# Will this change to a Trainium2 kernel pass its check?

The kernel runs 3 model parts in a row (gte, moonl, ernie) on the 8 cores of one Trainium2 chip. It is written with Tile and Bass and kept as a source tree under src/, which a build step joins into one file. The check builds it, runs it in the instruction-level simulator with the race detector on, and compares the outputs with a reference. The source before the change passes.

## The change

~~~diff
--- a/src/common/exchange.py
+++ b/src/common/exchange.py
@@ -1,10 +1,13 @@
 from src.common.kit import CORES
+from src.common.order import wait_for
 GROUPS = [list(range(CORES))]
-def exchange(kit, moves, lane="a"):
+def exchange(kit, moves, lane="a", behind=None):
     with kit.tc.collective(replica_groups=GROUPS, shared_outs=[m[1] for m in moves], sems=len(moves), stream=lane) as cc:
         incs = []
         for (kind, out, src, pattern, sizes), sem in zip(moves, cc.sems):
             incs.append(cc.remote_dma_broadcast_einops(out, src, remote_sem=sem, sizes=sizes, **{kind: pattern}))
+            if behind:
+                wait_for(kit, cc.triggers[-1], kit.marks[behind])
         for (_, out, _, _, _), sem, inc in zip(moves, cc.sems, incs):
             cc.wait_inc(sem, inc, acquire=[out])
 def gather(out, src):
--- a/src/gte/finish.py
+++ b/src/gte/finish.py
@@ -1,7 +1,6 @@
 from src.common.exchange import exchange, gather
 from src.common.ffn import add_shares
 from src.common.kit import Alu
-from src.common.order import wait_for
 from src.common.transpose import columns_to_rows
 from src.gte.config import SPAN, SPANS
 from src.gte.output import norm
@@ -11,11 +10,10 @@
         ps = add_shares(kit, f"gte_finish{s}", 6 + s, kit.sb(f"gte_recv{s}")[:])
         kit.nc.vector.tensor_tensor(out=x, in0=ps[:].rearrange("p (t n) -> p t n", n=SPAN), in1=x1, op=Alu.add)
         norm(kit, y, None, x, s, "gte_g_m", "gte_b_m")
+def rows(kit):
+    columns_to_rows(kit, kit.sb("gte_y_tok")[:], kit.sb("gte_y")[:], 3)
 def send(kit):
-    rows = kit.sb("gte_y_tok")
-    (copy,) = columns_to_rows(kit, rows[:], kit.sb("gte_y")[:], 3)
-    wait_for(kit, copy, kit.marks["moonl_queries"])
     every = kit.sb("gte_y_all")
-    exchange(kit, [gather(every[:], rows[:])], "out")
+    exchange(kit, [gather(every[:], kit.sb("gte_y_tok")[:])], "out", behind="moonl_queries")
     kit.nc.sync.dma_start(out=kit.outs[0][:, :].rearrange("(i r) d -> i r d", r=8), in_=every[:])
 
--- a/src/gte/load.py
+++ b/src/gte/load.py
@@ -37,21 +37,23 @@
         ps = kit.ps(6 + c, [P, 8, TOKENS], BF16)
         for s in range(8):
             nc.tensor.transpose(ps[:, s, :], rep[:, c, s, :], kit.mats["ident"][:TOKENS, :TOKENS])
-        copy(out[:, c, :], ps[:].rearrange("p s i -> p (s i)"))
-    nc.scalar.copy(kit.sb("gte_cs_own")[:], out[:, :, bass.ds(kit.half_act * QUERIES, QUERIES)])
+        copy(out[:, c, :].rearrange("p (i s) -> p i s", s=8), ps[:].rearrange("p s i -> p i s"))
+        nc.scalar.copy(kit.sb("gte_cs_own")[:, c, :].rearrange("p (s i) -> p s i", s=4), ps[:, bass.ds(kit.half_act * 4, 4), :])
 def bias_columns(kit):
     ps = kit.ps(7, [P, 4], BF16)
     kit.nc.tensor.transpose(ps[:], kit.sb("gte_bias_rows")[:], kit.mats["ident"][:4, :4])
     kit.nc.vector.tensor_copy(kit.sb("gte_bias")[:], ps[:])
 def columns(kit, tile):
-    nc, rows = kit.nc, kit.sb(f"gte_rows{tile}")
+    nc, rows, cols = kit.nc, kit.sb(f"gte_rows{tile}"), kit.sb("gte_cols")
     ps = kit.ps(tile % 2, [P, TILES, P], BF16)
     for k in range(TILES):
         nc.tensor.transpose(ps[:, k, :], rows[:].rearrange("t (p k) -> t k p", k=TILES)[:, k, :], kit.mats["ident"])
-    copy = nc.scalar.copy if tile % 2 else nc.vector.tensor_copy
-    out = kit.sb("gte_cols")[:].rearrange("p k (s i) -> p k s i", s=8)
-    for k in range(0, TILES, 3):
-        copy(out[:, k : k + 3, :, 16 * tile : 16 * tile + 16], ps[:, k : k + 3, :].rearrange("p k (i s) -> p k s i", s=8))
+    for k, copy in ((0, nc.vector.tensor_copy), (3, nc.scalar.copy)):
+        copy(cols[:, k : k + 3, tile * P : (tile + 1) * P], ps[:, k : k + 3, :])
+def half_columns(kit, tile):
+    src = kit.sb("gte_cols")[:, :, tile * P : (tile + 1) * P].rearrange("p k (i s) -> p k s i", s=8)
+    out = kit.sb("gte_cols_own")[:].rearrange("p k (s i) -> p k s i", s=4)[:, :, :, 16 * tile : 16 * tile + 16]
+    kit.nc.scalar.copy(out, src[:, :, bass.ds(kit.half_act * 4, 4), :])
 def own_columns(kit):
     nc, bias, w, x = kit.nc, kit.sb("gte_bias_v"), (kit.sb("gte_w_o"), kit.sb("gte_w_o_rest")), kit.sb("gte_x")
     ps = kit.ps(3, [P, 2, GROUPS], BF16)
--- a/src/gte/plan.py
+++ b/src/gte/plan.py
@@ -1,5 +1,5 @@
 from src.common.kit import BF16, F32, P
-from src.common.stages import G_ATT, G_END, G_FFN, G_OUT, G_QKV, LOAD, M_ATT, M_OUT
+from src.common.stages import G_ATT, G_END, G_FFN, G_OUT, G_QKV, LOAD, M_OUT, M_QKV
 from src.gte.config import ALL, COLS, GROUPS, HEADS, KEY_TILES, QUERIES, SPAN, SPANS, TILES, TOKENS, WIDTH
 def bufs(buf):
     weights = [buf(f"gte_w_{w}", (P, TILES, COLS), BF16, LOAD, G_ATT) for w in ("k", "q", "v")]
@@ -17,7 +17,7 @@
         ]
     return weights + spans + [
         *(buf(f"gte_rows{tile}", (P, WIDTH), BF16, LOAD, G_QKV) for tile in range(KEY_TILES)),
-        buf("gte_cols", (P, TILES, ALL), BF16, LOAD, G_ATT),
+        buf("gte_cols", (P, TILES, ALL), BF16, LOAD, G_QKV),
         buf("gte_x_tok", (TOKENS, WIDTH), BF16, LOAD, G_ATT),
         buf("gte_x", (P, TILES, TOKENS), BF16, G_ATT, G_OUT),
         buf("gte_cs_tok", (TOKENS, 2, 8, 32), BF16, LOAD, G_QKV),
@@ -30,8 +30,9 @@
         buf("gte_bias_v", (P, 2, GROUPS), BF16, G_ATT, G_ATT),
         buf("gte_x_plus", (P, TILES, TOKENS), F32, G_ATT, G_OUT),
         buf("gte_half", (P, 2), F32, LOAD, G_ATT),
-        buf("gte_raw0", (P, 1, QUERIES), BF16, G_QKV, G_QKV),
-        buf("gte_raw1", (P, 1, QUERIES), BF16, G_QKV, G_QKV),
+        *(buf(f"gte_raw_k{i}", (P, 2, P), BF16, G_QKV, G_QKV) for i in range(2)),
+        *(buf(f"gte_raw_q{i}", (P, 1, QUERIES), BF16, G_QKV, G_QKV) for i in range(2)),
+        buf("gte_cols_own", (P, TILES, QUERIES), BF16, G_QKV, G_QKV),
         buf("gte_k", (P, 2, ALL), BF16, G_QKV, G_ATT),
         buf("gte_v", (P, KEY_TILES, COLS), BF16, G_QKV, G_ATT),
         buf("gte_q", (P, HEADS, QUERIES), BF16, LOAD, G_ATT),
@@ -50,7 +51,7 @@
         buf("gte_x1", (P, TILES, TOKENS), F32, G_OUT, G_END),
         buf("gte_sum2", (P, TILES, TOKENS), F32, G_FFN, G_END),
         buf("gte_y", (P, TILES, TOKENS), BF16, G_END, M_OUT),
-        buf("gte_y_tok", (TOKENS, WIDTH), BF16, M_ATT, M_OUT),
-        buf("gte_y_all", (TOKENS, 8, WIDTH), BF16, M_ATT, M_OUT),
+        buf("gte_y_tok", (TOKENS, WIDTH), BF16, M_QKV, M_OUT),
+        buf("gte_y_all", (TOKENS, 8, WIDTH), BF16, M_QKV, M_OUT),
     ]
 
--- a/src/gte/qkv.py
+++ b/src/gte/qkv.py
@@ -1,43 +1,49 @@
-import concourse.bass as bass
 from concourse.mybir import EngineType
 from src.common.kit import Act, P
 from src.common.rope import turn
 from src.gte.config import COLS, HEADS, KEY_TILES, QUERIES, TILES, place
-from src.gte.load import angles, bias_columns, columns
-PIECES = (("k", 0, 0), ("k", 1, 0), ("k", 0, 1), ("k", 1, 1), ("q", 0, 0), ("q", 1, 0))
-def _project(kit, n):
-    (which, tile, half), nc, cols = PIECES[n], kit.nc, kit.sb("gte_cols")
-    w, ps, column = kit.sb(f"gte_w_{which}"), kit.ps(2 + n % 2, [P, 1, QUERIES]), 2 * (which == "k") + tile
-    own = bass.ds(kit.half_pe * QUERIES, QUERIES) if which == "q" else slice(half * QUERIES, (half + 1) * QUERIES)
+from src.gte.load import angles, bias_columns, columns, half_columns
+def _keys(kit, n):
+    nc, cols, w, raw = kit.nc, kit.sb("gte_cols"), kit.sb("gte_w_k"), kit.sb(f"gte_raw_k{n % 2}")
+    ps = kit.ps(2 + n % 2, [P, 2, P])
+    for tile in range(2):
+        for k in range(TILES):
+            nc.tensor.matmul(ps[:, tile, :], lhsT=w[:, k, 64 * tile : 64 * tile + P], rhs=cols[:, k, n * P : (n + 1) * P], start=k == 0, stop=k == TILES - 1)
+        nc.scalar.activation(raw[:, tile, :], ps[:, tile, :], Act.Identity, bias=kit.sb("gte_bias")[:, 2 + tile : 3 + tile])
+def _turn_keys(kit, n):
+    at = slice(n * P, (n + 1) * P)
+    turn(kit, kit.sb(f"gte_raw_k{n % 2}")[:], kit.mats["gte_swap"], kit.sb("gte_cs")[:, :, at], 4 + n % 2, (f"turn_one{n % 2}", f"turn_two{n % 2}"),
+         [(slice(0, P), kit.sb("gte_k")[:, :, at])])
+def _values(kit, n):
+    nc, cols, w = kit.nc, kit.sb("gte_cols"), kit.sb("gte_w_v")
+    ps = kit.ps(6 + n % 2, [P, COLS])
     for k in range(TILES):
-        nc.tensor.matmul(ps[:, 0, :], lhsT=w[:, k, 64 * tile : 64 * tile + P], rhs=cols[:, k, own], start=k == 0, stop=k == TILES - 1)
-    nc.scalar.activation(kit.sb(f"gte_raw{n % 2}")[:], ps[:], Act.Identity, bias=kit.sb("gte_bias")[:, column : column + 1])
-def _turn(kit, n):
-    which, tile, half = PIECES[n]
-    if which == "k":
-        writes = [(slice(0, P), kit.sb("gte_k")[:, tile : tile + 1, half * QUERIES : (half + 1) * QUERIES])]
-        cs = kit.sb("gte_cs")[:, :, half * QUERIES : (half + 1) * QUERIES]
-    else:
-        writes = [(place(h)[1], kit.sb("gte_q")[place(h)[1], h : h + 1, :]) for h in range(HEADS) if place(h)[0] == tile]
-        cs = kit.sb("gte_cs_own")
-    turn(kit, kit.sb(f"gte_raw{n % 2}")[:], kit.mats["gte_swap"], cs, 4 + n % 2, (f"turn_one{n % 2}", f"turn_two{n % 2}"), writes)
-def _values(kit, tile):
-    nc, cols, w = kit.nc, kit.sb("gte_cols"), kit.sb("gte_w_v")
-    ps = kit.ps(tile % 2, [P, COLS])
+        nc.tensor.matmul(ps[:], lhsT=cols[:, k, n * P : (n + 1) * P], rhs=w[:, k, :], start=k == 0, stop=k == TILES - 1)
+    nc.vector.tensor_copy(kit.sb("gte_v")[:, n, :], ps[:])
+def _queries(kit, tile):
+    nc, cols, w = kit.nc, kit.sb("gte_cols_own"), kit.sb("gte_w_q")
+    ps = kit.ps(2 + (KEY_TILES + tile) % 2, [P, 1, QUERIES])
     for k in range(TILES):
-        nc.tensor.matmul(ps[:], lhsT=cols[:, k, tile * P : (tile + 1) * P], rhs=w[:, k, :], start=k == 0, stop=k == TILES - 1)
-    nc.scalar.copy(kit.sb("gte_v")[:, tile, :], ps[:])
+        nc.tensor.matmul(ps[:, 0, :], lhsT=w[:, k, 64 * tile : 64 * tile + P], rhs=cols[:, k, :], start=k == 0, stop=k == TILES - 1)
+    nc.scalar.activation(kit.sb(f"gte_raw_q{tile}")[:], ps[:], Act.Identity, bias=kit.sb("gte_bias")[:, tile : tile + 1])
+def _turn_queries(kit, tile):
+    writes = [(place(h)[1], kit.sb("gte_q")[place(h)[1], h : h + 1, :]) for h in range(HEADS) if place(h)[0] == tile]
+    n = (KEY_TILES + tile) % 2
+    turn(kit, kit.sb(f"gte_raw_q{tile}")[:], kit.mats["gte_swap"], kit.sb("gte_cs_own"), 4 + n, (f"turn_one{n}", f"turn_two{n}"), writes)
 def qkv(kit):
     with kit.tc.manual_schedule(engines={EngineType.PE, EngineType.Activation, EngineType.DVE}):
         angles(kit)
-        for tile in range(KEY_TILES):
-            columns(kit, tile)
         bias_columns(kit)
-        _project(kit, 0)
-        for n in range(len(PIECES)):
-            if n + 1 < len(PIECES):
-                _project(kit, n + 1)
-            _turn(kit, n)
-            if n < KEY_TILES:
-                _values(kit, n)
+        for n in range(KEY_TILES):
+            columns(kit, n)
+            if n:
+                _turn_keys(kit, n - 1)
+            _keys(kit, n)
+            half_columns(kit, n)
+            _values(kit, n)
+        _queries(kit, 0)
+        _turn_keys(kit, KEY_TILES - 1)
+        _queries(kit, 1)
+        for tile in range(2):
+            _turn_queries(kit, tile)
 
--- a/src/moonl/plan.py
+++ b/src/moonl/plan.py
@@ -35,10 +35,10 @@
         buf("moonl_lat_all", (P, 8, 2 * TOKENS), BF16, G_END, M_ATT),
         buf("moonl_k_rot_all", (P, 8, TOKENS), BF16, G_END, M_ATT),
         *(buf(f"moonl_h_all{half}", (P, 8, TILES // 2 * TOKENS), BF16, G_END, M_QKV) for half in range(2)),
-        buf("moonl_lat_tiles", (P, 2, BLOCKS, P), BF16, M_ATT, M_ATT),
+        buf("moonl_lat_tiles", (P, 2, BLOCKS, P), BF16, M_QKV, M_ATT),
         buf("moonl_k", (P, OWN, ALL), BF16, LOAD, M_ATT),
         buf("moonl_q", (P, OWN, ALL), BF16, LOAD, M_ATT),
-        buf("moonl_v", (P, BLOCKS, OWN * 64), BF16, M_ATT, M_ATT),
+        buf("moonl_v", (P, BLOCKS, OWN * 64), BF16, M_QKV, M_ATT),
         buf("moonl_max", (P, OWN * BLOCKS), F32, M_ATT, M_ATT),
         buf("moonl_diag", (P, OWN * BLOCKS, P), BF16, M_ATT, M_ATT),
         buf("moonl_p", (P, OWN, BLOCKS, ALL), BF16, M_ATT, M_ATT),
--- a/src/schedule.py
+++ b/src/schedule.py
@@ -37,11 +37,11 @@
     kit = Kit(tc, ins, outs, Arena(tc, stack, bufs))
     kit.vec, kit.tables, kit.stream = vec, Tables(kit), Stream(kit)
     stage = Stages(kit)
-    kit.half_pe, kit.half_act = tc.nc.tensor.partition_id() // 4, tc.nc.scalar.partition_id() // 4
+    kit.half_act = tc.nc.scalar.partition_id() // 4
     kit.me = tc.nc.gpsimd.partition_id()
     kit.half = kit.me // 4
     (ident, swaps), (tiles, angles) = consts(kit), gte_load.tokens(kit)
-    stage.stream(None, ident, angles, tiles, gte_load.projection(kit, "k"), gte_load.biases(kit), swaps, gte_load.projection(kit, "q"), gte_load.projection(kit, "v"))
+    stage.stream(None, ident, angles, tiles[:1], gte_load.projection(kit, "k"), gte_load.biases(kit), tiles[1:2], gte_load.projection(kit, "v"), swaps, tiles[2:], gte_load.projection(kit, "q"))
     kit.me_sync = tc.nc.sync.partition_id()
     stage.fence()
     kit.tables.switch(EXP_LN)
@@ -67,12 +67,13 @@
     stage("moonl latents", moonl_qkv.normed, moonl_qkv.latents)
     stage.fence()
     stage("ernie keys", ernie_cache.transposes(2, 4), warm_up(6))
+    stage("gte rows", gte_finish.rows)
     stage.fence()
     stage("moonl heads", moonl_qkv.heads)
+    stage("gte send", gte_finish.send)
     stage.fence()
     stage("moonl attention", moonl_attention.attention)
     stage.fence()
-    stage("gte send", gte_finish.send)
     stage.stream("moonl_queries", *weights("ernie", "q"))
     stage("warm", warm_up(6))
     stage("moonl output", moonl_output.output)
~~~

## Review

The diff moves the call of gte_finish.send in src/schedule.py from after moonl attention to just after moonl heads, ahead of a fence, and makes it wait on the mark moonl_queries. What is the complete order of stages, fences and streams around these calls?

~~~text
$ cat -n src/schedule.py | sed -n '30,109p'
30	from src.moonl import qkv as moonl_qkv
31	VECTORS = (("gte_g_a", 768), ("gte_b_a", 768), ("gte_g_m", 768), ("gte_b_m", 768), ("moonl_g_a", 1024), ("moonl_g_c", 256),
32	           ("moonl_g_m", 1024), ("ernie_g_a", 1024), ("ernie_g_m", 1024))
33	def run(tc, ins, outs, stack):
34	    vec = Vectors(VECTORS)
35	    bufs = const_bufs(Buf, E_END) + scratch_bufs(Buf) + vec.bufs(Buf, E_END)
36	    bufs += gte_plan.bufs(Buf) + moonl_plan.bufs(Buf) + ernie_plan.bufs(Buf)
37	    kit = Kit(tc, ins, outs, Arena(tc, stack, bufs))
38	    kit.vec, kit.tables, kit.stream = vec, Tables(kit), Stream(kit)
39	    stage = Stages(kit)
40	    kit.half_pe, kit.half_act = tc.nc.tensor.partition_id() // 4, tc.nc.scalar.partition_id() // 4
41	    kit.me = tc.nc.gpsimd.partition_id()
42	    kit.half = kit.me // 4
43	    (ident, swaps), (tiles, angles) = consts(kit), gte_load.tokens(kit)
44	    stage.stream(None, ident, angles, tiles, gte_load.projection(kit, "k"), gte_load.biases(kit), swaps, gte_load.projection(kit, "q"), gte_load.projection(kit, "v"))
45	    kit.me_sync = tc.nc.sync.partition_id()
46	    stage.fence()
47	    kit.tables.switch(EXP_LN)
48	    stage("gte prepare", set_consts, warm_up(8))
49	    stage.fence()
50	    stage("gte small", gte_load.clear, gte_load.load_own, moonl_load.clear, vec.load, moonl_load.load, ernie_load.load)
51	    stage.stream(None, gte_load.output_weight(kit), *weights("gte", "gate", "up", "down"), *weights("moonl", "kv", "lift", "q", "o", "gate", "up", "down"))
52	    stage("gte qkv", gte_qkv.qkv)
53	    stage("gte attention", gte_attention.attention)
54	    stage.fence()
55	    stage("prepare", turn_vectors, gte_load.own_columns)
56	    stage.fence()
57	    stage("gte output", gte_output.output)
58	    stage("prepare", moonl_load.turn_weight, moonl_load.prepare, ernie_load.prepare, warm_up(8))
59	    stage.fence()
60	    stage("gte ffn", gte_ffn.ffn)
61	    stage.stream("gte_ffn", "ernie_keys", *weights("ernie", "k", "v"))
62	    stage.fence()
63	    stage("ernie keys", ernie_cache.transposes(0, 2))
64	    stage.fence()
65	    stage("gte finish", gte_finish.finish)
66	    stage.stream("gte_finish1", "ernie_vals")
67	    stage("moonl latents", moonl_qkv.normed, moonl_qkv.latents)
68	    stage.fence()
69	    stage("ernie keys", ernie_cache.transposes(2, 4), warm_up(6))
70	    stage.fence()
71	    stage("moonl heads", moonl_qkv.heads)
72	    stage.fence()
73	    stage("moonl attention", moonl_attention.attention)
74	    stage.fence()
75	    stage("gte send", gte_finish.send)
76	    stage.stream("moonl_queries", *weights("ernie", "q"))
77	    stage("warm", warm_up(6))
78	    stage("moonl output", moonl_output.output)
79	    stage("ernie keys", ernie_cache.transposes(4, 6), warm_up(4))
80	    stage.fence()
81	    stage("moonl ffn", moonl_ffn.ffn)
82	    stage.stream("moonl_ffn", ernie_load.output_weight(kit, 0), ernie_load.output_weight(kit, 1))
83	    stage.fence()
84	    stage("moonl finish", moonl_finish.first)
85	    stage.stream("moonl_finish0", *weights("ernie", "gate", "up", "down"))
86	    stage("ernie qkv", ernie_qkv.normed, ernie_qkv.queries_and_keys, ernie_qkv.values)
87	    stage.fence()
88	    stage("ernie attention", ernie_attention.attention)
89	    stage("ernie output", ernie_output.output)
90	    stage.fence()
91	    stage("moonl send", moonl_finish.second, moonl_finish.send)
92	    stage.fence()
93	    stage("ernie ffn", ernie_ffn.ffn, warm_up(6))
94	    stage.fence()
95	    stage("ernie finish", ernie_finish.finish)
96	def weights(layer, *names):
97	    return [f"{layer}_w_{n}" for n in names]
98	def warm_up(count):
99	    return lambda kit: warm(kit, count, 7)
100	def turn_vectors(kit):
101	    kit.vec.turn(kit, 3)
102	class Stages:
103	    def __init__(self, kit):
104	        self.kit = kit
105	    def __call__(self, name, *parts):
106	        with self.kit.nc.named_scope(name.replace(" ", "_")):
107	            for part in parts:
108	                part(self.kit)
109	    def fence(self):
~~~

The stage order was shown: gte send stands on line 75 after the fence of line 74, and line 76 streams ernie q behind moonl_queries. Those lines do not show where the mark is set. The hazards so far are lost fence order before the exchange, and an engine order that blocks. What do fence and stream do on the lines after 109?

~~~text
$ cat -n src/schedule.py | sed -n '102,125p'
102	class Stages:
103	    def __init__(self, kit):
104	        self.kit = kit
105	    def __call__(self, name, *parts):
106	        with self.kit.nc.named_scope(name.replace(" ", "_")):
107	            for part in parts:
108	                part(self.kit)
109	    def fence(self):
110	        self.kit.tc.no_sync_barrier()
111	    def stream(self, gate, *loads, queue=None):
112	        flat = []
113	        for load in loads:
114	            flat += load_of(self.kit, load) if isinstance(load, str) else load
115	        with self.kit.nc.named_scope(f"stream_{gate}"):
116	            return self.kit.stream.window(f"stream_{gate}", flat, self.kit.marks.get(gate), queue)
117	def load_of(kit, name):
118	    if name in ("ernie_keys", "ernie_vals"):
119	        return ernie_load.cache(kit, name, name.replace("keys", "k_past").replace("vals", "v_past"))
120	    return weight(kit, name)
~~~

Besides the fence, the diff reads kit.marks[behind], drops kit.half_pe, and waits with wait_for on the last of cc.triggers. Where in src/ are marks written and read, is half_pe used elsewhere, and who calls wait_for, exchange and columns_to_rows?

~~~text
$ grep -rnE 'marks|half_pe|half_act|wait_for|exchange\(|columns_to_rows|moonl_queries|tile_critical|priority|fence|add_dep|after\(' src
src/gte/output.py:14:                kit.marks.setdefault("gte_output", mm)
src/gte/output.py:20:        exchange(kit, [gather(kit.sb(f"gte_x1_all{s}")[:], half[:])], "ab"[s])
src/gte/finish.py:4:from src.common.order import wait_for
src/gte/finish.py:5:from src.common.transpose import columns_to_rows
src/gte/finish.py:16:    (copy,) = columns_to_rows(kit, rows[:], kit.sb("gte_y")[:], 3)
src/gte/finish.py:17:    wait_for(kit, copy, kit.marks["moonl_queries"])
src/gte/finish.py:19:    exchange(kit, [gather(every[:], rows[:])], "out")
src/gte/attention.py:54:    exchange(kit, [scatter(kit.sb("gte_mix_recv")[:], kit.sb("gte_mix")[:])], "a")
src/gte/attention.py:56:    exchange(kit, [scatter(kit.sb("gte_mix_rest_recv")[:], kit.sb("gte_mix_rest")[:])], "b")
src/gte/ffn.py:14:        exchange(kit, [scatter(kit.sb(f"gte_recv{s}")[:], part[:])], "ab"[s])
src/gte/load.py:41:    nc.scalar.copy(kit.sb("gte_cs_own")[:], out[:, :, bass.ds(kit.half_act * QUERIES, QUERIES)])
src/gte/qkv.py:11:    own = bass.ds(kit.half_pe * QUERIES, QUERIES) if which == "q" else slice(half * QUERIES, (half + 1) * QUERIES)
src/ernie/output.py:12:    exchange(kit, [gather(kit.sb("ernie_x1_all")[:], x1[:])])
src/ernie/finish.py:3:from src.common.transpose import columns_to_rows
src/ernie/finish.py:10:    columns_to_rows(kit, rows[:], y[:], 1, [kit.nc.vector.tensor_copy, kit.nc.scalar.copy])
src/ernie/ffn.py:25:    exchange(kit, [gather(kit.sb("ernie_recv")[:], part[:])])
src/moonl/output.py:20:        exchange(kit, [gather(kit.sb(f"moonl_h2_all{s}")[:], h2[:])], "ab"[s])
src/moonl/finish.py:4:from src.common.transpose import columns_to_rows
src/moonl/finish.py:16:    columns_to_rows(kit, rows[:], kit.sb("moonl_y")[:], 1)
src/moonl/finish.py:17:    exchange(kit, [gather(every[:], rows[:])], "out")
src/moonl/attention.py:42:    exchange(kit, [scatter(kit.sb("moonl_mix_recv")[:], out[:])])
src/moonl/ffn.py:14:        exchange(kit, [scatter(kit.sb(f"moonl_recv{s}")[:], part[:])], "ab"[s])
src/moonl/qkv.py:17:        exchange(kit, [gather(kit.sb(f"moonl_h_all{half}")[:], h[:, 4 * half : 4 * half + 4, :].rearrange("p t n -> p (t n)"))], lane)
src/moonl/qkv.py:33:    exchange(kit, [gather(kit.sb("moonl_lat_all")[:], lat[:]), gather(kit.sb("moonl_k_rot_all")[ROPED], k_rot)])
src/moonl/qkv.py:42:            kit.marks.setdefault("moonl_queries", mm)
src/schedule.py:40:    kit.half_pe, kit.half_act = tc.nc.tensor.partition_id() // 4, tc.nc.scalar.partition_id() // 4
src/schedule.py:46:    stage.fence()
src/schedule.py:49:    stage.fence()
src/schedule.py:54:    stage.fence()
src/schedule.py:56:    stage.fence()
src/schedule.py:59:    stage.fence()
src/schedule.py:62:    stage.fence()
src/schedule.py:64:    stage.fence()
src/schedule.py:68:    stage.fence()
src/schedule.py:70:    stage.fence()
src/schedule.py:72:    stage.fence()
src/schedule.py:74:    stage.fence()
src/schedule.py:76:    stage.stream("moonl_queries", *weights("ernie", "q"))
src/schedule.py:80:    stage.fence()
src/schedule.py:83:    stage.fence()
(55 lines in all)
~~~

A fence is tc.no_sync_barrier on line 110 of src/schedule.py, half_pe has one reader in the old qkv.py, and the mark is set at src/moonl/qkv.py line 42. The grep output printed 40 of 55 lines, so the definitions in order.py stay open. Which matmul is the mark, and what do the moonl heads write and in which psum banks?

~~~text
$ cat -n src/moonl/qkv.py | sed -n '1,80p'
1	from concourse.mybir import EngineType
2	from src.common.exchange import exchange, gather
3	from src.common.kit import Act, Alu, P
4	from src.common.norm import inverse_rms, scale
5	from src.common.project import project
6	from src.common.rope import turn
7	from src.moonl.config import ALL, BLOCKS, DIMS, EPS, FIRST, LATENT, NOPE, OF_GTE, OWN, ROPE, ROPED, TILES, TOKENS, WIDTH, source
8	def normed(kit):
9	    x, h, rstd = kit.sb("gte_y"), kit.sb("moonl_h"), kit.sb("rstd0")[:, :TOKENS]
10	    squares = kit.sb("square0")[:, : OF_GTE * TOKENS].rearrange("p (t n) -> p t n", n=TOKENS)
11	    own = x[:, :, FIRST:]
12	    kit.nc.vector.tensor_tensor(out=squares, in0=own, in1=own, op=Alu.mult)
13	    inverse_rms(kit, rstd, squares, [source(t) for t in range(TILES)], WIDTH, EPS, 0)
14	    gain = kit.vec.col("moonl_g_a")
15	    scale(kit, h[:], own, gain, rstd, "ffn_act0")
16	    for half, lane in enumerate("bc"):
17	        exchange(kit, [gather(kit.sb(f"moonl_h_all{half}")[:], h[:, 4 * half : 4 * half + 4, :].rearrange("p t n -> p (t n)"))], lane)
18	def latents(kit):
19	    nc, w, h, lat, raw = kit.nc, kit.sb("moonl_w_kv"), kit.sb("moonl_h"), kit.sb("moonl_lat"), kit.sb("moonl_raw_k")
20	    ps, rot = kit.ps(1, [P, 2, TOKENS]), kit.ps(2, [P, 1, TOKENS])
21	    project(kit, ps, TILES, lambda k, m: w[:, k, m * P : (m + 1) * P], lambda k: h[:, k, :])
22	    for k in range(TILES):
23	        nc.tensor.matmul(rot[ROPED, 0, :], lhsT=w[:, k, LATENT:], rhs=h[:, k, :], start=k == 0, stop=k == TILES - 1)
24	    squares = kit.sb("half0")[:, : 2 * TOKENS].rearrange("p (t n) -> p t n", n=TOKENS)
25	    nc.scalar.activation(squares, ps[:], Act.Square)
26	    rstd = kit.sb("mean")[:, :TOKENS]
27	    inverse_rms(kit, rstd, squares, range(2), LATENT, EPS, 0)
28	    gain = kit.vec.col("moonl_g_c")
29	    scale(kit, lat[:].rearrange("p (t n) -> p t n", n=TOKENS), ps[:], gain, rstd, "ffn_act1")
30	    nc.scalar.copy(raw[ROPED], rot[ROPED])
31	    k_rot = kit.sb("moonl_k_rot")[ROPED]
32	    turn(kit, raw[ROPED], kit.mats["moonl_swap"], kit.sb("moonl_cs"), 3, ("turn_one0", "turn_two0"), [(ROPED, k_rot.unsqueeze(1))], ROPED)
33	    exchange(kit, [gather(kit.sb("moonl_lat_all")[:], lat[:]), gather(kit.sb("moonl_k_rot_all")[ROPED], k_rot)])
34	def queries(kit):
35	    nc, w, every, q, raw = kit.nc, kit.sb("moonl_w_q_turned"), [kit.sb(f"moonl_h_all{i}") for i in range(2)], kit.sb("moonl_q"), kit.sb("moonl_raw_q")
36	    banks = [kit.ps(4 + part, [P, ALL]) for part in range(2)]
37	    for part, (low, high) in enumerate(((0, P), (P, OWN * DIMS))):
38	        for k in range(TILES):
39	            h = every[k // 4][:, :, k % 4 * TOKENS : (k % 4 + 1) * TOKENS].rearrange("p r (j i) -> p j r i", j=BLOCKS)
40	            out = banks[part][: high - low, :].rearrange("p (j r i) -> p j r i", j=BLOCKS, r=8)
41	            mm = nc.tensor.matmul(out, lhsT=w[:, k, low:high], rhs=h, start=k == 0, stop=k == TILES - 1)
42	            kit.marks.setdefault("moonl_queries", mm)
43	        if part == 0:
44	            nc.scalar.copy(raw[NOPE:], banks[0][NOPE:].unsqueeze(1))
45	            lift_keys(kit)
46	            rows = slice(NOPE, P)
47	            writes = [(slice(NOPE + ROPE * n, NOPE + ROPE * (n + 1)), q[ROPED, n : n + 1, :]) for n in range(OWN)]
48	            turn(kit, raw[rows], kit.mats["moonl_swap"], kit.sb("moonl_cs_all"), 6, ("turn_one0", "turn_two0"), writes, rows)
49	    for part in range(2):
50	        nc.scalar.copy(q[:NOPE, part, :], banks[part][:NOPE])
51	def lift_keys(kit):
52	    nc, w, lat, keys = kit.nc, kit.sb("moonl_w_lift"), kit.sb("moonl_lat_tiles"), kit.sb("moonl_k")
53	    every, rot = kit.sb("moonl_lat_all"), kit.sb("moonl_k_rot_all")
54	    for k in range(2):
55	        src = by_block(every[:, :, k * TOKENS : (k + 1) * TOKENS])
56	        nc.vector.tensor_copy(lat[:, k].rearrange("p j (r i) -> p j r i", r=8), src)
57	    for h in range(OWN):
58	        ps = kit.ps(h, [NOPE, ALL])
59	        for k in range(2):
60	            nc.tensor.matmul(ps[:], lhsT=w[:, k, h * P : h * P + NOPE], rhs=lat[:, k].rearrange("p j n -> p (j n)"), start=k == 0, stop=k == 1)
61	        nc.vector.tensor_copy(keys[:NOPE, h, :], ps[:])
62	        nc.gpsimd.tensor_copy(blocks(keys[ROPED, h, :]), by_block(rot[ROPED]))
63	def lift_values(kit):
64	    nc, w, lat = kit.nc, kit.sb("moonl_w_lift"), kit.sb("moonl_lat_tiles")
65	    ps = kit.ps(2, [P, BLOCKS, OWN, 64])
66	    for j in range(BLOCKS):
67	        for k in range(2):
68	            cols = w[:, k, :].rearrange("p (h c) -> p h c", h=OWN)[:, :, NOPE:]
69	            nc.tensor.matmul(ps[:, j], lhsT=lat[:, k, j, :], rhs=cols, start=j == 0 and k == 0, stop=k == 1, skip_group_check=True)
70	    nc.scalar.copy(kit.sb("moonl_v")[:], ps[:].rearrange("p j h c -> p j (h c)"))
71	def heads(kit):
72	    with kit.tc.manual_schedule(engines={EngineType.PE}):
73	        queries(kit)
74	        lift_values(kit)
75	def by_block(view):
76	    return view.rearrange("p r (j i) -> p j r i", j=BLOCKS)
77	def blocks(tile):
78	    return tile.rearrange("p (j r i) -> p j r i", j=BLOCKS, r=8)
~~~

The previous search cut off before src/common, where wait_for and the exchange live. How does wait_for in src/common/order.py add the order?

~~~text
$ grep -rnE . src/common/order.py
1:from concourse import mybir
2:_DATA = mybir.DependencyReason.DATA
3:SYNC = mybir.DependencyInfo(mybir.DependencyClass.Sync, _DATA)
4:NO_SYNC = mybir.DependencyInfo(mybir.DependencyClass.NoSync, _DATA)
5:def _inst(x):
6:    inner = getattr(x, "ins", None)
7:    return inner if hasattr(inner, "name") else x
8:def wait_for(kit, later, earlier):
9:    kit.tc.add_manual_dep(_inst(later), _inst(earlier).name, SYNC)
10:def issue_behind(kit, later, earlier):
11:    kit.tc.add_manual_dep(_inst(later), _inst(earlier).name, NO_SYNC)
~~~

Lines 38 to 42 of src/moonl/qkv.py mark the first query matmul, which reads moonl_h_all0, and wait_for adds a Sync dependency. The diff also moves gte_y_all, which other cores write, from M_ATT to M_QKV. Which tiles in the moonl plan live in which stages, with what sizes?

~~~text
$ grep -rnE . src/moonl/plan.py
1:from src.common.kit import BF16, F32, P
2:from src.common.stages import E_END, E_OUT, G_ATT, G_END, G_FFN, G_OUT, LOAD, M_ATT, M_END, M_FFN, M_OUT, M_QKV
3:from src.moonl.config import ALL, BLOCKS, DIMS, OWN, SPAN, SPANS, TILES, TOKENS, WIDTH
4:def bufs(buf):
5:    spans = []
6:    for s in range(len(SPANS)):
7:        spans += [
8:            buf(f"moonl_h2_{s}", (P, TILES * SPAN), BF16, M_OUT, M_FFN),
9:            buf(f"moonl_h2_all{s}", (P, 8, TILES * SPAN), BF16, M_ATT, M_FFN),
10:            buf(f"moonl_hid{s}", (P, 3, 8 * SPAN), BF16, M_FFN, M_FFN),
11:            buf(f"moonl_part{s}", (P, 8, TILES * SPAN), BF16, M_FFN, M_END),
12:            buf(f"moonl_recv{s}", (P, 8, TILES * SPAN), BF16, M_FFN, E_OUT),
13:        ]
14:    return spans + [
15:        buf("moonl_w_kv", (P, TILES, 288), BF16, LOAD, M_QKV),
16:        buf("moonl_w_q", (P, TILES, OWN * DIMS), BF16, LOAD, G_FFN),
17:        buf("moonl_w_q_turned", (P, TILES, OWN * DIMS), BF16, G_OUT, M_QKV),
18:        buf("moonl_w_lift", (P, 2, 256), BF16, LOAD, M_QKV),
19:        buf("moonl_w_o", (P, TILES, WIDTH), BF16, LOAD, M_OUT),
20:        buf("moonl_w_gate", (P, TILES, 352), BF16, LOAD, M_FFN),
21:        buf("moonl_w_up", (P, TILES, 352), BF16, LOAD, M_FFN),
22:        buf("moonl_w_down", (P, 3, WIDTH), BF16, LOAD, M_FFN),
23:        buf("moonl_cs_tok", (TOKENS, 2, 16), BF16, LOAD, G_ATT),
24:        buf("moonl_cs_rep", (TOKENS, 2, P), BF16, LOAD, G_ATT),
25:        buf("moonl_cs", (P, 2, TOKENS), BF16, LOAD, M_QKV),
26:        buf("moonl_all_tok", (P, 2, BLOCKS, 16), BF16, LOAD, G_ATT),
27:        buf("moonl_all_rep", (P, 2, BLOCKS, P), BF16, LOAD, G_ATT),
28:        buf("moonl_cs_all", (P, 2, ALL), BF16, LOAD, M_QKV),
29:        buf("moonl_masks", (P, 2, P), BF16, LOAD, M_ATT),
30:        buf("moonl_h", (P, TILES, TOKENS), BF16, M_QKV, M_QKV),
31:        buf("moonl_lat", (P, 2 * TOKENS), BF16, M_QKV, M_QKV),
32:        buf("moonl_raw_k", (P, 1, TOKENS), BF16, M_QKV, M_QKV),
33:        buf("moonl_k_rot", (P, TOKENS), BF16, M_QKV, M_QKV),
34:        buf("moonl_raw_q", (P, 1, ALL), BF16, M_QKV, M_QKV),
35:        buf("moonl_lat_all", (P, 8, 2 * TOKENS), BF16, G_END, M_ATT),
36:        buf("moonl_k_rot_all", (P, 8, TOKENS), BF16, G_END, M_ATT),
37:        *(buf(f"moonl_h_all{half}", (P, 8, TILES // 2 * TOKENS), BF16, G_END, M_QKV) for half in range(2)),
38:        buf("moonl_lat_tiles", (P, 2, BLOCKS, P), BF16, M_ATT, M_ATT),
39:        buf("moonl_k", (P, OWN, ALL), BF16, LOAD, M_ATT),
40:        buf("moonl_q", (P, OWN, ALL), BF16, LOAD, M_ATT),
(52 lines in all)
~~~

In lib/, which file and lines define the collective, its triggers list and the remote broadcast, so that the place of the new wait can be decided?

~~~text
$ grep -rnE 'triggers|def collective|def remote_dma_broadcast_einops|def wait_inc|def add_manual_dep|def no_sync_barrier' lib/concourse
(library or docs, not printed)
~~~

The list shows moonl_h, moonl_lat and moonl_k_rot in M_QKV, and both moonl_h_all tiles from G_END. The lib/ listing pointed to lib/concourse/bass.py line 811 and lib/concourse/tile_rust.pyi lines 675, 695 and 824, while the owner of triggers stayed unseen. How does the Arena place a tile from the plan?

~~~text
$ grep -rnE . src/common/arena.py
1:import math
2:from typing import NamedTuple
3:from concourse import mybir
4:SBUF_BYTES = 206 * 1024
5:BANK_BYTES = 2048
6:ALIGN = 32
7:class Buf(NamedTuple):
8:    name: str
9:    shape: tuple
10:    dtype: object
11:    born: int
12:    last: int
13:    @property
14:    def bytes(self):
15:        size = math.prod(self.shape[1:]) * mybir.dt.size(self.dtype)
16:        return -(-size // ALIGN) * ALIGN
17:def place(bufs, limit=SBUF_BYTES):
18:    out, done = {}, []
19:    for b in sorted(bufs, key=lambda b: -b.bytes * (b.last - b.born + 1)):
20:        taken = sorted((out[o.name], out[o.name] + o.bytes) for o in done if o.born <= b.last and b.born <= o.last)
21:        at = 0
22:        for low, high in taken:
23:            if at + b.bytes <= low:
24:                break
25:            at = max(at, high)
26:        assert at + b.bytes <= limit, f"no room for {b.name}: {at} + {b.bytes} bytes"
27:        assert b.name not in out, b.name
28:        out[b.name] = at
29:        done.append(b)
30:    return out
31:class Arena:
32:    def __init__(self, tc, stack, bufs):
33:        self.bufs = {b.name: b for b in bufs}
34:        self.offsets = place(bufs)
35:        self.pool = stack.enter_context(tc.sbuf_pool(name="arena", bufs=1))
36:        self.banks = stack.enter_context(tc.psum_pool(name="banks", bufs=1))
37:        self.tiles = {}
38:        self.count = 0
39:    def sb(self, name):
40:        if name not in self.tiles:
(48 lines in all)
~~~

Lines 19 to 30 of src/common/arena.py share bytes between tiles whose stages do not overlap, so a new birth or end can shift the placement; the stage counts were not in that file. Which tiles in src/ have G_END or M_QKV as birth or end?

~~~text
$ grep -rnE '(G_END|M_QKV|[0-9, ]+G_QKV\)).*|_recv|^[A-Z_, ]+= range|transposes' src
src/gte/output.py:9:        w, mixed, recv = kit.sb(f"gte_w_o{part}"), kit.sb(f"gte_mixed{part}"), kit.sb(f"gte_mix{part}_recv")
src/gte/plan.py:2:from src.common.stages import G_ATT, G_END, G_FFN, G_OUT, G_QKV, LOAD, M_ATT, M_OUT
src/gte/plan.py:15:            buf(f"gte_part{s}", (P, 8, TILES * SPAN), BF16, G_FFN, G_END),
src/gte/plan.py:16:            buf(f"gte_recv{s}", (P, 8, TILES * SPAN), BF16, G_FFN, G_END),
src/gte/plan.py:19:        *(buf(f"gte_rows{tile}", (P, WIDTH), BF16, LOAD, G_QKV) for tile in range(KEY_TILES)),
src/gte/plan.py:23:        buf("gte_cs_tok", (TOKENS, 2, 8, 32), BF16, LOAD, G_QKV),
src/gte/plan.py:24:        buf("gte_cs_rep", (TOKENS, 2, 8, P), BF16, LOAD, G_QKV),
src/gte/plan.py:25:        buf("gte_cs", (P, 2, ALL), BF16, LOAD, G_QKV),
src/gte/plan.py:26:        buf("gte_cs_own", (P, 2, QUERIES), BF16, LOAD, G_QKV),
src/gte/plan.py:27:        buf("gte_bias_rows", (4, P), BF16, LOAD, G_QKV),
src/gte/plan.py:28:        buf("gte_bias", (P, 4), F32, LOAD, G_QKV),
src/gte/plan.py:33:        buf("gte_raw0", (P, 1, QUERIES), BF16, G_QKV, G_QKV),
src/gte/plan.py:34:        buf("gte_raw1", (P, 1, QUERIES), BF16, G_QKV, G_QKV),
src/gte/plan.py:45:        buf("gte_mix_recv", (P, 8, TOKENS), BF16, LOAD, G_OUT),
src/gte/plan.py:46:        buf("gte_mix_rest_recv", (64, 8, TOKENS), BF16, LOAD, G_OUT),
src/gte/plan.py:50:        buf("gte_x1", (P, TILES, TOKENS), F32, G_OUT, G_END),
src/gte/plan.py:51:        buf("gte_sum2", (P, TILES, TOKENS), F32, G_FFN, G_END),
src/gte/plan.py:52:        buf("gte_y", (P, TILES, TOKENS), BF16, G_END, M_OUT),
src/gte/finish.py:11:        ps = add_shares(kit, f"gte_finish{s}", 6 + s, kit.sb(f"gte_recv{s}")[:])
src/gte/attention.py:54:    exchange(kit, [scatter(kit.sb("gte_mix_recv")[:], kit.sb("gte_mix")[:])], "a")
src/gte/attention.py:56:    exchange(kit, [scatter(kit.sb("gte_mix_rest_recv")[:], kit.sb("gte_mix_rest")[:])], "b")
src/gte/ffn.py:14:        exchange(kit, [scatter(kit.sb(f"gte_recv{s}")[:], part[:])], "ab"[s])
src/ernie/plan.py:2:from src.common.stages import E_ATT, E_END, E_FFN, E_OUT, E_QKV, G_ATT, G_END, G_FFN, LOAD, M_END, M_FFN, M_OUT, M_QKV
src/ernie/plan.py:7:        buf("ernie_vals", (P, PAIRS, PAST, P), BF16, G_END, E_ATT),
src/ernie/plan.py:8:        buf("ernie_keys_t", (P, PAIRS, PAST, P), BF16, G_END, E_ATT),
src/ernie/plan.py:9:        buf("ernie_w_q", (P, TILES, 2048), BF16, M_QKV, E_QKV),
src/ernie/plan.py:40:        buf("ernie_recv", (P, 8, TILES * ALL), BF16, E_FFN, E_END),
src/ernie/finish.py:7:    ps = add_shares(kit, "ernie_finish", 0, kit.sb("ernie_recv")[:])
src/ernie/ffn.py:25:    exchange(kit, [gather(kit.sb("ernie_recv")[:], part[:])])
src/ernie/cache.py:3:def transposes(first, last):
src/moonl/output.py:7:    nc, w, mix, x = kit.nc, kit.sb("moonl_w_o"), kit.sb("moonl_mix_recv"), kit.sb("gte_y")
src/moonl/plan.py:2:from src.common.stages import E_END, E_OUT, G_ATT, G_END, G_FFN, G_OUT, LOAD, M_ATT, M_END, M_FFN, M_OUT, M_QKV
src/moonl/plan.py:12:            buf(f"moonl_recv{s}", (P, 8, TILES * SPAN), BF16, M_FFN, E_OUT),
src/moonl/plan.py:15:        buf("moonl_w_kv", (P, TILES, 288), BF16, LOAD, M_QKV),
src/moonl/plan.py:17:        buf("moonl_w_q_turned", (P, TILES, OWN * DIMS), BF16, G_OUT, M_QKV),
src/moonl/plan.py:18:        buf("moonl_w_lift", (P, 2, 256), BF16, LOAD, M_QKV),
src/moonl/plan.py:25:        buf("moonl_cs", (P, 2, TOKENS), BF16, LOAD, M_QKV),
src/moonl/plan.py:28:        buf("moonl_cs_all", (P, 2, ALL), BF16, LOAD, M_QKV),
src/moonl/plan.py:30:        buf("moonl_h", (P, TILES, TOKENS), BF16, M_QKV, M_QKV),
src/moonl/plan.py:31:        buf("moonl_lat", (P, 2 * TOKENS), BF16, M_QKV, M_QKV),
(54 lines in all)
~~~

gte_y_all at M_QKV may reuse bytes of gte_part, gte_recv, gte_x1 and gte_sum2, all ended at G_END; the first query matmul reads h rows of all 8 cores, each sent after its core's finish, which bears on that reuse. What does the collective of lib/ append to triggers?

~~~text
$ grep -rnE '\btriggers\b|def collective|def wait_inc|def remote_dma_broadcast|class .*Collective|must (not )?be (added|called)|already (scheduled|lowered)' lib/concourse/tile.py
(library or docs, not printed)
~~~

The result pointed to lib/concourse/tile.py lines 603, 710, 727 and 952 to 1007, where each broadcast appends its trigger in order; what wait_inc does was not shown. Is the appended instruction the one that starts the transfer?

~~~text
$ cat -n lib/concourse/tile.py | sed -n '952,1031p'
(library or docs, not printed)
~~~

The appended instruction is the gpsimd trigger that starts the transfer, and by lib/concourse/tile.py a broadcast carries the entry-barrier wait when, within the current basic block, no operation of its collective came before it. Still open: the diff ends gte_cols at G_QKV and reorders keys. Which tiles are born at G_ATT, and where are gte_cols, gte_k, gte_v and gte_cs used?

~~~text
$ grep -rnE '(BF16|F32), G_ATT,|"gte_cols"|"gte_k"|"gte_v"|"gte_cs"|"gte_cs_tok"|gte_rows|tiles = |tiles, |^(LOAD|G_|M_)|def ps|\.ps\(bank|skip_group_check' src
src/gte/config.py:21:    tiles = TILES
src/gte/config.py:22:    hidden_tiles = (128, 128, 128)
src/gte/output.py:13:                mm = nc.tensor.matmul(ps[:, m, :], lhsT=w[:, g, m * P : (m + 1) * P], rhs=mixed[:, g, :], start=first, stop=False, skip_group_check=True)
src/gte/plan.py:13:            buf(f"gte_x1_all{s}", (P, 8, TILES * SPAN), BF16, G_ATT, G_FFN),
src/gte/plan.py:19:        *(buf(f"gte_rows{tile}", (P, WIDTH), BF16, LOAD, G_QKV) for tile in range(KEY_TILES)),
src/gte/plan.py:20:        buf("gte_cols", (P, TILES, ALL), BF16, LOAD, G_ATT),
src/gte/plan.py:22:        buf("gte_x", (P, TILES, TOKENS), BF16, G_ATT, G_OUT),
src/gte/plan.py:23:        buf("gte_cs_tok", (TOKENS, 2, 8, 32), BF16, LOAD, G_QKV),
src/gte/plan.py:25:        buf("gte_cs", (P, 2, ALL), BF16, LOAD, G_QKV),
src/gte/plan.py:30:        buf("gte_bias_v", (P, 2, GROUPS), BF16, G_ATT, G_ATT),
src/gte/plan.py:31:        buf("gte_x_plus", (P, TILES, TOKENS), F32, G_ATT, G_OUT),
src/gte/plan.py:35:        buf("gte_k", (P, 2, ALL), BF16, G_QKV, G_ATT),
src/gte/plan.py:36:        buf("gte_v", (P, KEY_TILES, COLS), BF16, G_QKV, G_ATT),
src/gte/plan.py:39:        buf("gte_diag", (P, 8, P), BF16, G_ATT, G_ATT),
src/gte/plan.py:40:        buf("gte_p", (P, HEADS, KEY_TILES, QUERIES), BF16, G_ATT, G_ATT),
src/gte/plan.py:41:        buf("gte_inv0", (P, QUERIES), F32, G_ATT, G_ATT),
src/gte/plan.py:42:        buf("gte_inv1", (64, QUERIES), F32, G_ATT, G_ATT),
src/gte/plan.py:43:        buf("gte_mix", (P, 8, TOKENS), BF16, G_ATT, G_OUT),
src/gte/plan.py:44:        buf("gte_mix_rest", (64, 8, TOKENS), BF16, G_ATT, G_OUT),
src/gte/attention.py:9:    nc, q, keys, low = kit.nc, kit.sb("gte_q"), kit.sb("gte_k"), kit.sb("gte_max")
src/gte/attention.py:18:    nc, q, keys, diag = kit.nc, kit.sb("gte_q"), kit.sb("gte_k"), kit.sb("gte_diag")
src/gte/attention.py:20:    nc.tensor.matmul(ps[:], lhsT=keys[:, place(head)[0], tile * P : (tile + 1) * P], rhs=q[:, head, :], start=True, stop=False, skip_group_check=True)
src/gte/attention.py:27:    v, p = kit.sb("gte_v"), kit.sb("gte_p")
src/gte/load.py:7:    tiles, tok = [kit.sb(f"gte_rows{tile}") for tile in range(KEY_TILES)], kit.sb("gte_cs_tok")
src/gte/load.py:34:    nc, tok, rep, out = kit.nc, kit.sb("gte_cs_tok"), kit.sb("gte_cs_rep"), kit.sb("gte_cs")
src/gte/load.py:47:    nc, rows = kit.nc, kit.sb(f"gte_rows{tile}")
src/gte/load.py:52:    out = kit.sb("gte_cols")[:].rearrange("p k (s i) -> p k s i", s=8)
src/gte/load.py:65:                nc.tensor.matmul(add[:, m : m + 1], lhsT=w[part][:, g, m * P : (m + 1) * P], rhs=bias[:rows, part, g : g + 1], start=part == g == m == 0, stop=part == 1, skip_group_check=True)
src/gte/qkv.py:9:    (which, tile, half), nc, cols = PIECES[n], kit.nc, kit.sb("gte_cols")
src/gte/qkv.py:18:        writes = [(slice(0, P), kit.sb("gte_k")[:, tile : tile + 1, half * QUERIES : (half + 1) * QUERIES])]
src/gte/qkv.py:19:        cs = kit.sb("gte_cs")[:, :, half * QUERIES : (half + 1) * QUERIES]
src/gte/qkv.py:25:    nc, cols, w = kit.nc, kit.sb("gte_cols"), kit.sb("gte_w_v")
src/gte/qkv.py:29:    nc.scalar.copy(kit.sb("gte_v")[:, tile, :], ps[:])
src/ernie/config.py:19:    hidden_tiles = (128, 128, 128)
src/ernie/output.py:9:            nc.tensor.matmul(ps[:, m, :], lhsT=w[k // 8][:, k % 8, m * P : (m + 1) * P], rhs=mix[:, :, k], start=k == 0 and m == 0, stop=k == HEADS - 1, skip_group_check=True)
src/ernie/attention.py:12:                             start=t % HALF == 0 and pair == 0, stop=False, skip_group_check=True)
src/ernie/attention.py:13:    nc.tensor.matmul(cols(PAST), lhsT=kit.sb("ernie_new_rows")[:], rhs=kit.sb("ernie_new_mask")[:], start=False, stop=False, skip_group_check=True)
src/ernie/attention.py:16:        nc.tensor.matmul(out, lhsT=k_new[:, kv, :], rhs=q[:, :, kv * GROUP : (kv + 1) * GROUP], start=False, stop=False, skip_group_check=True)
src/ernie/attention.py:30:        nc.tensor.matmul(out, lhsT=kit.ones[:COLS, :], rhs=diag[:].unsqueeze(1).to_broadcast([COLS, HALF, COLS]), start=False, stop=True, skip_group_check=True)
src/ernie/attention.py:40:                nc.tensor.matmul(acc[:, 0, cols], lhsT=vals[:, pair, t, :], rhs=p[:, t, cols], start=pair == 0 and t == 0, stop=False, skip_group_check=True)
(78 lines in all)
~~~

The grep showed gte_k sliced by key tile and gte_v fetched in gte/attention.py; its 40 of 78 lines showed only the first line of the body of gte_load.tokens and did not show the stage numbers or kit.ps. Those points, the arena sum and the release side of the entry barrier stay open. Does the changed kernel pass the check?

## Verdict

1. The change sends gte_y_tok before moonl attention, moves the wait from the row copy to the send trigger, moves births to M_QKV, and pipelines gte qkv with keys in another order. 2. Before, the copy waited for the first query matmul and stood behind the fence of src/schedule.py:74. Now wait_for (order.py:8-9) puts a Sync dependency on the gpsimd trigger itself (lib/concourse/tile.py:989-1007). The mark is set at moonl/qkv.py:41-42, in heads, ahead of the send, so no cycle shows. 3. Remote overwrite of gte_y_all weighs most. The marked matmul reads rows of all 8 cores, sent in normed after the finish stage, and the first trigger carries an entry-barrier wait. Arena.place (arena.py:17-30) separates tiles with overlapping stages, and the M_QKV birth keeps gte_y_all off tiles used in heads. The release side of the barrier was not read. 4. moonl_lat_tiles and moonl_v are written in heads, so birth at M_QKV fits. 5. gte_cols, gte_cs, gte_k and gte_v all take the new (i s) order, while gte_cols_own and gte_cs_own keep (s i) for the queries, so the pairs agree. 6. In the diff each bank of qkv is read before its next tile is written, in program order, so manual order likely holds no cycle. 7. Open: arena room, the loads in gte_load.tokens and kit.ps; these are weighed as likely harmless.

Forecast: passes.

## The check

~~~text
tile_stack_gte_moonl_ernie.py: 43 modules, 1379 lines
Relative error of output 0 in the simulator: 3.689e-03
Relative error of output 1 in the simulator: 6.508e-03
Relative error of output 2 in the simulator: 8.012e-03
1 passed
~~~

## What the pass rests on

The check passed with relative errors of 3.689e-03, 6.508e-03 and 8.012e-03. The diff lets the query matmuls read gte_cols_own, which half_columns fills one key tile at a time in the manually ordered qkv. What does the check report if the last key tile's copy is issued behind the first query projection?

In the changed qkv, each half_columns call writes 16 columns of every s group of gte_cols_own, and _queries(0) reads them all. The program order of the copies before _queries(0) likely guards that read. With the copy of the last key tile issued after _queries(0), the matmul should read the 16 columns of each group that this copy fills before they are written through gte_cols_own, which is a bad read.

~~~diff
--- a/src/gte/qkv.py
+++ b/src/gte/qkv.py
@@ -39,9 +39,11 @@
             if n:
                 _turn_keys(kit, n - 1)
             _keys(kit, n)
-            half_columns(kit, n)
+            if n + 1 < KEY_TILES:
+                half_columns(kit, n)
             _values(kit, n)
         _queries(kit, 0)
+        half_columns(kit, KEY_TILES - 1)
         _turn_keys(kit, KEY_TILES - 1)
         _queries(kit, 1)
         for tile in range(2):
~~~

Bad read: the simulator should stop on the first query matmul of gte qkv, on a read of gte_cols_own whose bytes are uninitialized or were last written through another tensor.

~~~text
tile_stack_gte_moonl_ernie.py: 43 modules, 1381 lines
E   concourse.bass_interp.WorkerFailure: Worker process crashed during simulation: 1 (exit code 1), 2 (exit code 1), 3 (exit code 1), 4 (exit code 1), 5 (exit code 1), 6 (exit code 1), 7 (exit code 1), 8 (exit code 1)
E   Worker 1 raised RuntimeError: Attempt to read data for sbuf tensor gte_cols_own_315 (id: 53) accessed memory that's partially uninitialized [len(self.mem_ids) = 172]
E   caused by RuntimeError: in instruction I-484: OpDebugInfo(OpDebugInfoData { op_name: None, tensorizer_id: None, filename: Some("tile_stack_gte_moonl_ernie.py"), lineno: Some(928), bass_funcname: Some("gte_qkv___queries"), kernel_name: Some("test_tile_stack_gte_moonl_ernie:timed_kernel/gte_qkv"), 
E   (The other workers' errors are in this exception's `raised`, and on stderr.)
1 failed
~~~

## Why

In src/gte/qkv.py of the changed kernel, one half_columns call per key tile fills gte_cols_own, 16 columns of each s group at a time, and all of them stand ahead of _queries(0), which reads every column. With the last call moved behind _queries(0), worker 1 stopped in _queries on a partially uninitialized read of gte_cols_own. That run bears out this order alone. The runs do not isolate the changed births and ends in the plans, the new key order, or the wait on moonl_queries, now put on the trigger of the gte send. In the source before the change and in the version that passed, the copies filling the columns that the gte query matmuls read came before those matmuls in program order; with one moved behind the first query projection, the check failed.

Read before the verdict: src/schedule.py:30-109, src/schedule.py:102-125, src/moonl/qkv.py:1-80, lib/concourse/tile.py:952-1031.
